# Will this change to a Trainium2 kernel pass its check?

The kernel runs 3 model parts in a row (falcon3, mt5d, qwen306) on the 8 cores of one Trainium2 chip. It is written with Tile and Bass and kept as a source tree under src/, which a build step joins into one file. The check builds it, runs it in the instruction-level simulator with the race detector on, and compares the outputs with a reference. The source before the change passes.

## The change

~~~diff
--- a/src/mt5d/ffn.py
+++ b/src/mt5d/ffn.py
@@ -5,7 +5,7 @@
 from src.mt5d.config import DIM, HALVES
 def gain(k, n):
     return k.c.col("mt5d_g_m").unsqueeze(3).to_broadcast([128, 3, 2, n])
-def first(k):
+def first(k, behind):
     p, c = k.m, k.c
     b, u, o = k.bank[1], k.bank[2], k.bank[7]
     split = "p (r m) n -> p r m n"
@@ -19,23 +19,17 @@
     h = k.V.up(k.dve.tensor_tensor(p.l_h[:].rearrange(split, m=2), p.l_x[:].rearrange(split, m=2), gain(k, 16), ALU.mult))
     k.P.wait(sq)
     for i in range(6):
-        mm = k.pe.matmul(k.bank[0][0:16, 0:1], p.l_sq[:, i, :], c.ones[:, 0:1], start=i == 0, stop=i == 5)
-    col = p.small[0:16, 16:17]
-    _, ready = norms.power(k, col, k.bank[0][0:16, 0:1], DIM, k.P.up(mm))
+        mm = k.pe.matmul(k.bank[0][:, 0:16], c.ones[:], p.l_sq[:, i, :], start=i == 0, stop=i == 5)
+    ready = norms.rsqrt(k, p.l_r[:], k.bank[0][:, 0:16], DIM, k.P.up(mm))
+    behind()
     k.P.wait(h, *p.w_in["gate"], *p.w_in["up"])
     for n, w in enumerate(t[:, :, 128 * m:128 * m + 128] for t in (p.gate, p.up) for m in range(2)):
         for j in range(6):
             mm = k.pe.matmul(u[:, 16 * n:16 * n + 16], w[:, j, :], p.l_h[:, j, :], start=n == 0 and j == 0, stop=j == 5, skip_group_check=True)
-    k.A.wait(k.P.up(mm))
-    taken = k.A.up(k.act.copy(p.l_u[:], u[:, 0:64]))
-    k.V.wait(ready)
-    diag = k.V.up(k.dve.tensor_scalar(p.diag[0:16, 0, 0:16], c.ident_f[0:16, 0:16], col, None, ALU.mult))
-    k.P.wait(diag)
-    mm = k.P.up(k.pe.matmul(k.bank[3][:, 0:16], c.ones_f[0:16, :], p.diag[0:16, 0, 0:16], start=True, stop=True))
-    k.V.wait(mm, taken)
+    k.V.wait(k.P.up(mm), ready)
     four = "p (i n) -> p i n"
-    r = k.bank[3][:, 0:16].unsqueeze(1).to_broadcast([128, 4, 16])
-    k.A.wait(k.V.up(k.dve.tensor_tensor(p.l_g[:].rearrange(four, i=4), p.l_u[:].rearrange(four, i=4), r, ALU.mult)))
+    r = p.l_r[:].unsqueeze(1).to_broadcast([128, 4, 16])
+    k.A.wait(k.V.up(k.dve.tensor_tensor(p.l_g[:].rearrange(four, i=4), u[:, 0:64].rearrange(four, i=4), r, ALU.mult)))
     k.V.wait(k.A.up(k.act.activation(p.l_act[:], p.l_g[:, 0:32], ACT.Gelu_apprx_tanh)))
     hid = k.V.up(k.dve.tensor_tensor(p.l_hid[:].rearrange("p m n -> p (m n)"), p.l_act[:], p.l_g[:, 32:64], ALU.mult))
     k.P.wait(hid, *p.w_in["down"])
--- a/src/mt5d/load.py
+++ b/src/mt5d/load.py
@@ -17,11 +17,11 @@
     dst = getattr(k.m, "w" + name)
     src = k.ins["mt5d_w_" + name][:, ds(k.head * 128, 128)].rearrange("(p kt) n -> p kt n", kt=6)
     k.m.w_in["w" + name] = [k.w.load(dst, dst[:], src)]
-def attentions(k):
-    for n in ("q", "k", "v", "cq"):
-        head_columns(k, n)
+def source(k):
     memory(k)
     memory_columns(k, "ck")
     memory_columns(k, "cv")
-    plain(k, "wo", "w_o")
+def heads(k):
+    for n in ("q", "k", "v", "cq"):
+        head_columns(k, n)
 
--- a/src/mt5d/plan.py
+++ b/src/mt5d/plan.py
@@ -1,11 +1,11 @@
 from src.common.arena import BF16, F32
-from src.common.stages import F_DOWN, F_DOWN2, F_FFN, F_FFN2, F_FRONT, M_CO, M_CROSS, M_FFN, M_MID, M_OUT, M_QKV, M_SELF, Q_ATT, Q_FFN, Q_OUT, Q_QKV
+from src.common.stages import F_DOWN, F_DOWN2, F_FFN, F_FFN2, F_FRONT, F_WO2, M_CO, M_CROSS, M_FFN, M_MID, M_OUT, M_QKV, M_SELF, Q_ATT, Q_FFN, Q_OUT, Q_QKV
 class Plan:
     def __init__(self, a):
         self.w_in = {}
-        A = a.region("A", 24, 15)
-        self.mem = A.take("m_mem", [128, 5, 768], BF16, (F_FFN, M_CROSS))
-        self.memT = A.take("m_memT", [128, 6, 640], BF16, (F_DOWN, M_CROSS))
+        C = a.region("C", 16)
+        self.mem = C.take("m_mem", [128, 5, 768], BF16, (F_FRONT, F_WO2))
+        self.memT = C.take("m_memT", [128, 6, 640], BF16, (F_FRONT, F_WO2))
         A = a.region("A", 0, 24)
         self.wo = A.take("m_wo", [128, 6, 768], BF16, (F_FFN, M_CROSS))
         self.wco = A.take("m_wco", [128, 6, 768], BF16, (M_QKV, M_FFN))
@@ -31,7 +31,7 @@
         self.hid = B.take("m_hid", [128, 2, 192], BF16, (M_FFN, Q_FFN))
         self.l_x = B.take("m_l_x", [128, 6, 16], F32, (M_FFN, M_FFN))
         self.l_sq, self.l_h = (B.take("m_l_" + n, [128, 6, 16], BF16, (M_FFN, M_FFN)) for n in ("sq", "h"))
-        self.l_u, self.l_g = (B.take("m_l_" + n, [128, 64], F32, (M_FFN, M_FFN)) for n in "ug")
+        self.l_r, self.l_g = (B.take("m_l_" + n, [128, w], F32, (M_FFN, M_FFN)) for n, w in (("r", 16), ("g", 64)))
         self.l_act = B.take("m_l_act", [128, 32], F32, (M_FFN, M_FFN))
         self.l_hid = B.take("m_l_hid", [128, 2, 16], BF16, (M_FFN, M_FFN))
         self.g = [B.take(f"m_g{i}", [128, 2, 192], F32, (M_FFN, Q_FFN)) for i in range(2)]
--- a/src/qwen306/plan.py
+++ b/src/qwen306/plan.py
@@ -1,12 +1,12 @@
 from src.common.arena import BF16, F32
-from src.common.stages import F_FFN2, M_CO, M_FFN, M_OUT, Q_ATT, Q_FFN, Q_OUT, Q_QKV
+from src.common.stages import F_FFN2, M_CO, M_FFN, M_OUT, M_SELF, Q_ATT, Q_FFN, Q_OUT, Q_QKV
 class Plan:
     def __init__(self, a):
         self.w_in = {}
         B = a.region("B1")
         self.v_past = B.take("q_v_past", [128, 16, 4, 128], BF16, (F_FFN2 + 1, Q_ATT))
         self.k_rows = B.take("q_k_rows", [128, 16, 4, 128], BF16, (F_FFN2 + 1, Q_QKV))
-        self.kT = a.region("A", 24).take("q_kT", [128, 16, 512], BF16, (M_CO, Q_ATT))
+        self.kT = a.region("A", 24).take("q_kT", [128, 16, 512], BF16, (M_SELF, Q_ATT))
         C = a.region("C")
         self.gate, self.up = (C.take("q_" + n, [128, 8, 384], BF16, (M_FFN, Q_FFN)) for n in ("gate", "up"))
         self.sum1 = a.region("X").take("q_sum1", [128, 8, 128], BF16, (M_CO, Q_OUT))
--- a/src/schedule.py
+++ b/src/schedule.py
@@ -27,7 +27,7 @@
         k.sp_rank = k.sp.partition_id()
         k.head = k.sp_rank % m_config.ACTIVE
         load.wo(k)
-        load.gate_up(k, 0, "gate")
+        m_load.source(k)
         k.c.make_rest(k)
         front.run(k)
     attention.send(k, 0)
@@ -37,18 +37,21 @@
     with Section(k):
         k.c.turn_cols(k, k.bank[6])
         front.own_x(k)
-        warm(k, 4, 11)
+        memory.turn(k, range(5), (0, 4, 7, 2, 5))
     for t in range(2):
         with Section(k):
             if t == 0:
                 k.w.hold_sent(p.mix[1])
+                load.gate_up(k, 0, "gate")
                 load.gate_up(k, 0, "up", 0, 1)
             wo.run(k, t)
         wo.send(k, t)
     with Section(k):
         wo.squares(k)
         wo.residual(k)
-        warm(k, 4, 14)
+        memory.keys(k, (4, 7))
+        memory.values(k, 3, 0, 4, k.A, k.act.copy)
+        memory.values(k, 6, 4, 5, k.V, k.dve.tensor_copy)
     wo.send_squares(k)
     wo.send_residual(k)
     with Section(k):
@@ -64,7 +67,9 @@
         ffn.finish(k, lambda: tables(k, SILU))
         down.first(k)
         down.product(k, (4, 5))
-        m_load.attentions(k)
+        m_load.heads(k)
+        load.down(k, 1, 4)
+        m_load.plain(k, "wo", "w_o")
     down.send(k)
 def mt5d(k):
     p = k.m
@@ -72,20 +77,19 @@
         qkv.gained(k, ("wq", "wk", "wv"), "mt5d_g_a")
         qkv.gained(k, ("wcq",), "mt5d_g_c")
         down.others(k, 6)
+        down.product(k, (6,))
     with Section(k):
         tables(k, LN_EXP)
         p.norm.square(p.y0[:], reduce.add_up(k, 0, 4))
-        memory.turn(k, (0, 1), (7, 0))
+        down.product(k, (8,), by_dve=True)
     qkv.send(k)
     with Section(k):
         k.w.hold(p.norm.factors(k.bank[5]))
-        load.down(k, 1, 4)
-        memory.turn(k, (2, 3, 4), (1, 2, 3))
+        q_load.keys(k, 0, 8)
+        down.product(k, (9,))
     qkv.send_factors(k)
     with Section(k):
-        memory.keys(k, (4, 7))
-        memory.values(k, 6, 0, 4, k.A, k.act.copy)
-        memory.values(k, 2, 4, 5, k.V, k.dve.tensor_copy)
+        down.product(k, (7, 10))
     with Section(k):
         m_attention.run(k)
         k.w.hold(p.mix_in)
@@ -93,10 +97,11 @@
         m_load.paired(k, "gate", "w_gate")
         m_load.paired(k, "up", "w_up")
         m_load.plain(k, "down", "w_down")
-        q_load.keys(k, 0, 8)
+        load.down(k, 2, 4)
     m_attention.send(k, 0)
     with Section(k):
-        down.product(k, (6, 7, 8, 9))
+        k.turner.run(k, 10, (0, 1, 2, 5))
+        down.product(k, (11,))
         reduce.copy(k)
         q_attention.zeros(k)
         q_qkv.gains(k)
@@ -105,15 +110,14 @@
         k.w.hold(p.mix_in)
         q_load.front(k, "q")
         q_load.front(k, "kv")
-        load.down(k, 2, 4)
+        q_load.values(k, 0, 2)
     m_attention.send(k, 1)
     with Section(k):
-        tables(k, GELU)
-        down.product(k, (10, 11))
         k.turner.run(k, 6, (4, 5, 6))
+        down.product(k, (12, 13))
     with Section(k):
-        k.w.hold(m_ffn.first(k))
-        q_load.values(k, 0, 8)
+        k.w.hold(m_ffn.first(k, lambda: tables(k, GELU)))
+        q_load.values(k, 2, 8)
     m_ffn.send_next(k)
     with Section(k):
         m_ffn.stream(k, (4, 5, 6), 0, 3)
@@ -125,7 +129,6 @@
     with Section(k):
         tables(k, LN_EXP)
         q_load.rest(k)
-        k.turner.run(k, 10, (0, 1, 2))
     with Section(k):
         q_qkv.take_x(k, 4)
         warm(k, 7, 4)
@@ -140,7 +143,7 @@
     with Section(k):
         k.w.hold_sent(p.part[0])
         q_load.plain(k, "down", "w_down")
-        down.product(k, (12, 13, 14, 15))
+        down.product(k, (14, 15))
     down.send_rest(k, 160, 368)
     with Section(k):
         m_reduce.run(k, (4, 5))
~~~

## Review

The diff moves calls between sections of src/schedule.py, moves the memory tiles to region C and lets q_kT begin at M_SELF. This look starts from the diff's hunks in src/schedule.py: in which section do the moved calls stand, and what stands around them?

~~~text
$ cat -n src/schedule.py | sed -n '1,80p'
1	from src.common.consts import Consts
2	from src.common.exchange import Exchange
3	from src.common.kernel import Kernel
4	from src.common.lines import Section
5	from src.common.norms import Columns
6	from src.common.warm import warm
7	from src.falcon3 import attention, down, ffn, front, load, plan, reduce, wo
8	from src.mt5d import attention as m_attention, config as m_config, cross, ffn as m_ffn, load as m_load, memory, plan as m_plan, qkv, reduce as m_reduce
9	from src.qwen306 import attention as q_attention, cache, config as q_config, ffn as q_ffn, load as q_load, plan as q_plan, qkv as q_qkv
10	LN_EXP, SILU, GELU = "natural_log_exp_and_others", "silu_and_others", "gelu_apprx_tanh_and_others"
11	def tables(k, name):
12	    k.act.preload_act_table_set(name)
13	def falcon3(k):
14	    p = k.f
15	    with Section(k):
16	        tables(k, LN_EXP)
17	        k.w.depth = 6
18	        load.x(k)
19	        k.c.make(k)
20	        load.gain(k)
21	        load.turn_rows(k)
22	        k.c.load(k)
23	        k.rank = k.pool.partition_id()
24	        load.own_x(k)
25	        k.c.load_core(k)
26	        load.qkv(k)
27	        k.sp_rank = k.sp.partition_id()
28	        k.head = k.sp_rank % m_config.ACTIVE
29	        load.wo(k)
30	        load.gate_up(k, 0, "gate")
31	        k.c.make_rest(k)
32	        front.run(k)
33	    attention.send(k, 0)
34	    with Section(k):
35	        attention.second(k)
36	    attention.send(k, 1)
37	    with Section(k):
38	        k.c.turn_cols(k, k.bank[6])
39	        front.own_x(k)
40	        warm(k, 4, 11)
41	    for t in range(2):
42	        with Section(k):
43	            if t == 0:
44	                k.w.hold_sent(p.mix[1])
45	                load.gate_up(k, 0, "up", 0, 1)
46	            wo.run(k, t)
47	        wo.send(k, t)
48	    with Section(k):
49	        wo.squares(k)
50	        wo.residual(k)
51	        warm(k, 4, 14)
52	    wo.send_squares(k)
53	    wo.send_residual(k)
54	    with Section(k):
55	        k.w.hold_sent(p.x1g[1])
56	        k.w.depth = 4
57	        load.gate_up(k, 0, "up", 1, 2)
58	        load.gate_up(k, 1)
59	        ffn.start(k)
60	        for group in (2, 3):
61	            load.gate_up(k, group)
62	        load.down(k, 0, 4)
63	        k.w.depth = 6
64	        ffn.finish(k, lambda: tables(k, SILU))
65	        down.first(k)
66	        down.product(k, (4, 5))
67	        m_load.attentions(k)
68	    down.send(k)
69	def mt5d(k):
70	    p = k.m
71	    with Section(k):
72	        qkv.gained(k, ("wq", "wk", "wv"), "mt5d_g_a")
73	        qkv.gained(k, ("wcq",), "mt5d_g_c")
74	        down.others(k, 6)
75	    with Section(k):
76	        tables(k, LN_EXP)
77	        p.norm.square(p.y0[:], reduce.add_up(k, 0, 4))
78	        memory.turn(k, (0, 1), (7, 0))
79	    qkv.send(k)
80	    with Section(k):
~~~

Lines 15 to 80 place load.gate_up(k, 0, "gate") in the first section and memory.turn beside qkv before the change; the diff puts both in falcon3 sections. The stages were not shown. This look reads on in src/schedule.py from the diff: where are the turner.run, down.product, q_load.values and load.down calls, and which calls come after them?

~~~text
$ cat -n src/schedule.py | sed -n '80,159p'
80	    with Section(k):
81	        k.w.hold(p.norm.factors(k.bank[5]))
82	        load.down(k, 1, 4)
83	        memory.turn(k, (2, 3, 4), (1, 2, 3))
84	    qkv.send_factors(k)
85	    with Section(k):
86	        memory.keys(k, (4, 7))
87	        memory.values(k, 6, 0, 4, k.A, k.act.copy)
88	        memory.values(k, 2, 4, 5, k.V, k.dve.tensor_copy)
89	    with Section(k):
90	        m_attention.run(k)
91	        k.w.hold(p.mix_in)
92	        m_load.plain(k, "wco", "w_co")
93	        m_load.paired(k, "gate", "w_gate")
94	        m_load.paired(k, "up", "w_up")
95	        m_load.plain(k, "down", "w_down")
96	        q_load.keys(k, 0, 8)
97	    m_attention.send(k, 0)
98	    with Section(k):
99	        down.product(k, (6, 7, 8, 9))
100	        reduce.copy(k)
101	        q_attention.zeros(k)
102	        q_qkv.gains(k)
103	    with Section(k):
104	        cross.run(k)
105	        k.w.hold(p.mix_in)
106	        q_load.front(k, "q")
107	        q_load.front(k, "kv")
108	        load.down(k, 2, 4)
109	    m_attention.send(k, 1)
110	    with Section(k):
111	        tables(k, GELU)
112	        down.product(k, (10, 11))
113	        k.turner.run(k, 6, (4, 5, 6))
114	    with Section(k):
115	        k.w.hold(m_ffn.first(k))
116	        q_load.values(k, 0, 8)
117	    m_ffn.send_next(k)
118	    with Section(k):
119	        m_ffn.stream(k, (4, 5, 6), 0, 3)
120	        m_ffn.rest(k, (4, 5, 6))
121	    m_ffn.send(k)
122	    down.send_rest(k, 0, 160)
123	def qwen306(k):
124	    p = k.q
125	    with Section(k):
126	        tables(k, LN_EXP)
127	        q_load.rest(k)
128	        k.turner.run(k, 10, (0, 1, 2))
129	    with Section(k):
130	        q_qkv.take_x(k, 4)
131	        warm(k, 7, 4)
132	        q_qkv.run(k, 4, 5, 6, 3)
133	        warm(k, 7, 5)
134	        q_attention.scores(k, 4, 5, 6)
135	        warm(k, 7, 7)
136	        q_attention.turned(k, 4, 5, 6)
137	        q_attention.mixed(k, 4)
138	        q_ffn.parts(k, p.wo, p.mix, 2, 2, p.part[0], p.mix_in, p.w_in["wo"])
139	    q_ffn.send(k, p.sum1, p.part[0])
140	    with Section(k):
141	        k.w.hold_sent(p.part[0])
142	        q_load.plain(k, "down", "w_down")
143	        down.product(k, (12, 13, 14, 15))
144	    down.send_rest(k, 160, 368)
145	    with Section(k):
146	        m_reduce.run(k, (4, 5))
147	    y1_in = m_reduce.send(k)
148	    with Section(k):
149	        p.x_in = q_ffn.total(k, p.sum1, 5, p.x, p.x0)
150	        p.norm.begin(p.x[:], "qwen306_g_m", p.x_in, p.h)
151	        warm(k, 7, 3)
152	        factor = p.norm.factors(k.bank[6])
153	        tables(k, SILU)
154	    with Section(k):
155	        hid = q_ffn.hidden(k, factor, 0)
156	    with Section(k):
157	        q_ffn.parts(k, p.down, p.hid, 3, 2, p.part[1], hid, p.w_in["down"])
158	        warm(k, 7, 8)
159	    sum2_in = k.x.to_first(p.sum2[:], lambda r: p.sum2[:, r, :], p.part[1][:])
~~~

Lines 85 to 128 show that k.turner.run(k, 10, (0, 1, 2)) stood after all the mt5d sections, and the diff moves it between the two attentions, with banks (0, 1, 2, 5). This look follows the name turner from there: where is it made, and which lines use it or name down.product and by_dve?

~~~text
$ grep -rnE 'turner|by_dve|def product|down_in|kT\b|k_rows|v_past' src
src/schedule.py:113:        k.turner.run(k, 6, (4, 5, 6))
src/schedule.py:128:        k.turner.run(k, 10, (0, 1, 2))
src/schedule.py:178:    k.turner = cache.Turner(k)
src/qwen306/plan.py:7:        self.v_past = B.take("q_v_past", [128, 16, 4, 128], BF16, (F_FFN2 + 1, Q_ATT))
src/qwen306/plan.py:8:        self.k_rows = B.take("q_k_rows", [128, 16, 4, 128], BF16, (F_FFN2 + 1, Q_QKV))
src/qwen306/plan.py:9:        self.kT = a.region("A", 24).take("q_kT", [128, 16, 512], BF16, (M_CO, Q_ATT))
src/qwen306/attention.py:17:            mm = k.pe.matmul(b[32 * j:32 * j + 32, :], p.qpad[:, 4 * j + i, :], p.kT[:, 4 * j + i, :], start=i == 0, stop=i == 3)
src/qwen306/attention.py:49:        k.P.wait(p.w_in["v_past"][i // 2])
src/qwen306/attention.py:51:            mm = k.pe.matmul(o[:, 2 * i:2 * i + 2], p.v_past[:, i, t, :], p.pT[:, t, 2 * i:2 * i + 2], start=False, stop=t == 3, skip_group_check=True)
src/qwen306/cache.py:11:            k.P.wait(free.get(bank), p.w_in["k_rows"][b // 2])
src/qwen306/cache.py:13:                full = k.pe.transpose(ps[:, 128 * t:128 * t + 128], p.k_rows[:, b, t, :], k.c.ident[:])
src/qwen306/cache.py:16:            free[bank] = line.up(copy(p.kT[:, b, :], ps[:, 0:512]))
src/qwen306/load.py:15:    past(k, "k_rows", "qwen306_k_past", lo, hi)
src/qwen306/load.py:20:    past(k, "v_past", "qwen306_v_past", lo, hi)
src/common/shards.py:14:        "qwen306_k_past": (None, ALL, None, None), "qwen306_v_past": (None, ALL, None, None),
src/mt5d/qkv.py:14:def product(k, w, b, at=0):
src/mt5d/out.py:2:def product(k, out, w, mix, tiles, lo, n, first=True):
src/falcon3/down.py:3:def move(k, i, b, full, by_dve=False):
src/falcon3/down.py:5:    line, copy = (k.V, k.dve.tensor_copy) if i % 2 or by_dve else (k.A, k.act.copy)
src/falcon3/down.py:14:    k.P.wait(p.hid_in[j], p.down_in[part][j])
src/falcon3/down.py:33:def product(k, tiles, by_dve=False):
src/falcon3/down.py:39:        move(k, i, k.bank[i % 4], k.P.up(mm), by_dve)
src/falcon3/plan.py:16:        self.down_in = [[], [], []]
src/falcon3/load.py:49:        p.down_in[part] += n * [k.w.load(p.down[part], p.down[part][:, j:j + n, :], src[:, j:j + n, :])]
~~~

The turner is a cache.Turner (src/schedule.py line 178), its k_rows wait and kT copies stand at src/qwen306/cache.py lines 11 to 16, and down.product and by_dve stand in src/falcon3/down.py. This look follows that hit in cache.py: what does a run wait for per bank, and does it wait for a bank's earlier readers outside it?

~~~text
$ cat -n src/qwen306/cache.py | sed -n '1,30p'
1	from src.common.arena import BF16
2	class Turner:
3	    def __init__(self, k):
4	        self.next = 0
5	    def run(self, k, count, banks):
6	        p, free = k.q, {}
7	        for i in range(count):
8	            b, bank = self.next, banks[i % len(banks)]
9	            self.next += 1
10	            ps = k.bank[bank].bitcast(BF16)
11	            k.P.wait(free.get(bank), p.w_in["k_rows"][b // 2])
12	            for t in range(4):
13	                full = k.pe.transpose(ps[:, 128 * t:128 * t + 128], p.k_rows[:, b, t, :], k.c.ident[:])
14	            line, copy = (k.A, k.act.copy) if b % 5 in (1, 3) else (k.V, k.dve.tensor_copy)
15	            line.wait(k.P.up(full))
16	            free[bank] = line.up(copy(p.kT[:, b, :], ps[:, 0:512]))
17	        return list(free.values())
~~~

The grep pointed to down.product at line 33 of src/falcon3/down.py, which moves tile i from bank i % 4, and to the down_in wait at line 14. This look follows it: which guards order the reuse of a bank by the products that the diff splits, and which part of the down weights does each tile need?

~~~text
$ cat -n src/falcon3/down.py | sed -n '1,60p'
1	from src.common.tokens import pairs
2	from src.falcon3.config import DOWN, MT5
3	def move(k, i, b, full, by_dve=False):
4	    p = k.f
5	    line, copy = (k.V, k.dve.tensor_copy) if i % 2 or by_dve else (k.A, k.act.copy)
6	    line.wait(full)
7	    for at, n in ((0, 24), (24, 8)) if i >= MT5 else ((0, 24),):
8	        src = b[:, 8 * at:8 * at + 8 * n].rearrange("p (s n) -> p s n", s=8)
9	        last = copy(p.part[1][:, :, 32 * (i - MT5) + at:32 * (i - MT5) + at + n] if i >= MT5 else p.part[0][:, :, 24 * i:24 * i + 24], src)
10	    p.bank_free[i % 4] = line.up(last)
11	def matmul(k, i, j):
12	    p, n = k.f, 256 if i >= MT5 else 192
13	    part = next(g for g in range(3) if i < DOWN[g + 1])
14	    k.P.wait(p.hid_in[j], p.down_in[part][j])
15	    return k.pe.matmul(k.bank[i % 4][:, 0:n], p.down[part][:, j, pairs(i - DOWN[part])], p.hid[:, j, 0:n], start=j == 0, stop=j == 7)
16	def others(k, bank):
17	    p, b = k.f, k.bank[bank]
18	    for i in range(MT5):
19	        for j in range(8):
20	            mm = k.pe.matmul(b[:, 64 * i:64 * i + 64], p.down[0][:, j, pairs(i)], p.hid[:, j, 192:256], start=i == 0 and j == 0, stop=j == 7,
21	                             skip_group_check=True)
22	    k.A.wait(k.P.up(mm))
23	    out = p.part[1][:, :, 320:368].rearrange("p s (i n) -> p s i n", i=MT5)
24	    k.A.up(k.act.copy(out, b[:, 0:384].rearrange("p (i s n) -> p s i n", i=MT5, s=8)))
25	def first(k):
26	    p = k.f
27	    k.P.wait(*(p.bank_free[i] for i in range(4)))
28	    for j in range(8):
29	        for i in range(4):
30	            mm = matmul(k, i, j)
31	            if j == 7:
32	                move(k, i, k.bank[i], k.P.up(mm))
33	def product(k, tiles, by_dve=False):
34	    p = k.f
35	    for i in tiles:
36	        k.P.wait(p.bank_free[i % 4])
37	        for j in range(8):
38	            mm = matmul(k, i, j)
39	        move(k, i, k.bank[i % 4], k.P.up(mm), by_dve)
40	def send(k):
41	    k.x.scatter(k.f.part_in[0][:], k.f.part[0][:], "R p S f -> S p R f")
42	def send_rest(k, lo, hi):
43	    k.x.scatter(k.f.part_in[1][:, :, lo:hi], k.f.part[1][:, :, lo:hi], "R p S f -> S p R f")
~~~

Lines 6 to 17 of cache.py start with an empty free map; down.py line 10 records bank_free for i % 4 alone, and product waits on it at line 36. The hazard so far is that banks 0 to 7 are shared across sections. From the Section name in src/schedule.py: what does a Section order between engines?

~~~text
$ cat -n src/common/lines.py | sed -n '1,80p'
1	class Counter:
2	    def __init__(self, k, name):
3	        self.k, self.sem, self.n, self.base, self.clocks = k, k.tc.alloc_semaphore(name), 0, 0, {}
4	        k.counters.append(self)
5	    def up(self, ins, by=1, line=None):
6	        ins.then_inc(self.sem, by)
7	        self.n += by
8	        self.clocks[self.n] = dict(line.seen)
9	        return self, self.n
10	def implies(mark, other):
11	    (who, n), (c, m) = mark, other
12	    return n >= m if who is c else who.clocks[n].get(c, 0) >= m
13	class Line(Counter):
14	    def __init__(self, k, eng, name):
15	        super().__init__(k, name)
16	        self.eng, self.seen, self.name, self.open = eng, {}, name, set()
17	    def up(self, ins):
18	        mark = super().up(ins, 1, self)
19	        for touched in self.open:
20	            self.k.section.touch(mark, *touched)
21	        self.open = set()
22	        return mark
23	    def wait(self, *marks):
24	        for m in marks:
25	            if m is None:
26	                continue
27	            who, n = m
28	            if n > who.base and n > self.seen.get(who, 0):
29	                self.eng.wait_ge(who.sem, n - who.base)
30	                for c, v in (*who.clocks[n].items(), (who, n)):
31	                    self.seen[c] = max(v, self.seen.get(c, 0))
32	class Engine:
33	    def __init__(self, line):
34	        self.line = line
35	    def __getattr__(self, name):
36	        method, line = getattr(self.line.eng, name), self.line
37	        def call(*args, **kw):
38	            named = (("out" if i == 0 else "", a) for i, a in enumerate(args))
39	            for key, a in (*named, *kw.items()):
40	                if hasattr(a, "tensor"):
41	                    line.open.add((a.tensor.name, key in ("out", "accum_out")))
42	            return method(*args, **kw)
43	        return call
44	class Section:
45	    def __init__(self, k):
46	        self.k, self.done, self.last = k, {}, {}
47	    def __enter__(self):
48	        for c in self.k.counters:
49	            c.base = c.n
50	        self.body = self.k.tc.tile_critical(done=self.done)
51	        self.body.__enter__()
52	        self.k.section = self
53	        return self
54	    def touch(self, mark, name, writes):
55	        who, n = mark
56	        self.last.setdefault((name, writes), {})[who] = n
57	    def marks(self, name):
58	        found = dict(self.last.get((name, True), {}))
59	        if not (found and name in self.k.arena.constants):
60	            for who, n in self.last.get((name, False), {}).items():
61	                found[who] = max(n, found.get(who, 0))
62	        found = list(found.items())
63	        return [m for m in found if not any(implies(o, m) for o in found if o is not m)]
64	    def __exit__(self, *exc):
65	        if exc[0] is None:
66	            for c in self.k.counters:
67	                if c.n > c.base:
68	                    self.done[c.sem, c.n - c.base] = []
69	                assert not getattr(c, "open", None), f"{c.name}: no mark behind the uses of {c.open}"
70	            for name in dict.fromkeys(name for name, _ in self.last):
71	                for who, n in self.marks(name):
72	                    self.done.setdefault((who.sem, n - who.base), []).append(self.k.arena.tensors[name][:])
73	        self.k.section = None
74	        return self.body.__exit__(*exc)
~~~

The diff moves m_mem and m_memT to region C at F_FRONT to F_WO2 and q_kT in region A to M_SELF. This look searches the region, stage and DOWN definitions: which tiles lie in regions C and A, at which offsets and for which stages?

~~~text
$ grep -rnE 'region\(|[ABCX]\.take|^[A-Z_, 0-9]+ = |^(DOWN|MT5)|F_WO2' src
src/schedule.py:10:LN_EXP, SILU, GELU = "natural_log_exp_and_others", "silu_and_others", "gelu_apprx_tanh_and_others"
src/qwen306/config.py:1:EPS = 1e-6
src/qwen306/config.py:2:DIM, TILES = 1024, 8
src/qwen306/config.py:3:SEQ = 16
src/qwen306/config.py:4:HEAD = 128
src/qwen306/config.py:5:SCALE = 0.088388348
src/qwen306/plan.py:6:        B = a.region("B1")
src/qwen306/plan.py:7:        self.v_past = B.take("q_v_past", [128, 16, 4, 128], BF16, (F_FFN2 + 1, Q_ATT))
src/qwen306/plan.py:8:        self.k_rows = B.take("q_k_rows", [128, 16, 4, 128], BF16, (F_FFN2 + 1, Q_QKV))
src/qwen306/plan.py:9:        self.kT = a.region("A", 24).take("q_kT", [128, 16, 512], BF16, (M_CO, Q_ATT))
src/qwen306/plan.py:10:        C = a.region("C")
src/qwen306/plan.py:11:        self.gate, self.up = (C.take("q_" + n, [128, 8, 384], BF16, (M_FFN, Q_FFN)) for n in ("gate", "up"))
src/qwen306/plan.py:12:        self.sum1 = a.region("X").take("q_sum1", [128, 8, 128], BF16, (M_CO, Q_OUT))
src/qwen306/plan.py:13:        self.sum2 = a.region("B0", 29.5).take("q_sum2", [128, 8, 128], BF16, (M_CO, Q_OUT))
src/qwen306/plan.py:14:        A = a.region("A")
src/qwen306/plan.py:15:        self.wq = A.take("q_wq", [128, 8, 256], BF16, (M_CO, Q_OUT))
src/qwen306/plan.py:16:        self.wk = A.take("q_wk", [128, 8, 128], BF16, (M_CO, Q_OUT))
src/qwen306/plan.py:17:        self.wv = A.take("q_wv", [128, 8, 128], BF16, (M_CO, Q_OUT))
src/qwen306/plan.py:18:        self.wo = A.take("q_wo", [128, 2, 1024], BF16, (M_OUT, Q_OUT))
src/qwen306/plan.py:19:        self.down = A.take("q_down", [128, 3, 1024], BF16, (M_OUT, Q_OUT))
src/qwen306/plan.py:20:        E = a.region("E", 0, 8)
src/qwen306/plan.py:44:        S = a.region("S", 13, 5)
src/common/stages.py:1:F_FRONT, F_ATT, F_WO, F_WO2, F_FFN, F_FFN2, F_DOWN, F_DOWN2 = range(8)
src/common/stages.py:2:M_QKV, M_SELF, M_MID, M_CROSS, M_CO, M_FFN, M_OUT = range(8, 15)
src/common/stages.py:3:Q_QKV, Q_ATT, Q_WO, Q_FFN, Q_OUT = range(15, 20)
src/common/stages.py:4:END = 20
src/common/arena.py:2:KIB = 1024
src/common/arena.py:3:REGIONS = {"K": 7, "A": 48, "B0": 32, "B1": 32, "C": 32, "D": 15, "E": 18, "S": 21, "X": 2.5}
src/common/arena.py:4:F32, BF16 = mybir.dt.float32, mybir.dt.bfloat16
src/common/arena.py:5:SIZE = {F32: 4, BF16: 2}
src/common/arena.py:29:    def region(self, name, at=0.0, size=None):
src/common/stream.py:2:DEPTH = 6
src/common/consts.py:5:NEG = -1.0e30
src/common/consts.py:6:LIFE = (F_FRONT, END)
src/common/consts.py:7:EPS = 1.0e-6
src/common/consts.py:8:ROWS = (("falcon3_g_m", 1), ("mt5d_g_a", 3), ("mt5d_g_c", 3), ("mt5d_g_m", 3), ("qwen306_g_a", 4), ("qwen306_g_m", 4))
src/common/consts.py:9:R = 18
src/common/consts.py:16:        region = k.arena.region("K")
src/common/exchange.py:3:ARMS = 128
src/common/shards.py:1:ALL = ("core_a", "core_b", "hbm")
(130 lines in all)
~~~

Section lines 47 to 74 restart each counter's base and hand the touched tensors to tile_critical as done marks, so inside a section of this kernel explicit waits order bank reuse between engines. The grep showed q_kT at A from 24 and q_gate and q_up in C, but was cut. This look opens the diff's mt5d plan: who lies in A and C, and where?

~~~text
$ cat -n src/mt5d/plan.py | sed -n '1,45p'
1	from src.common.arena import BF16, F32
2	from src.common.stages import F_DOWN, F_DOWN2, F_FFN, F_FFN2, F_FRONT, M_CO, M_CROSS, M_FFN, M_MID, M_OUT, M_QKV, M_SELF, Q_ATT, Q_FFN, Q_OUT, Q_QKV
3	class Plan:
4	    def __init__(self, a):
5	        self.w_in = {}
6	        A = a.region("A", 24, 15)
7	        self.mem = A.take("m_mem", [128, 5, 768], BF16, (F_FFN, M_CROSS))
8	        self.memT = A.take("m_memT", [128, 6, 640], BF16, (F_DOWN, M_CROSS))
9	        A = a.region("A", 0, 24)
10	        self.wo = A.take("m_wo", [128, 6, 768], BF16, (F_FFN, M_CROSS))
11	        self.wco = A.take("m_wco", [128, 6, 768], BF16, (M_QKV, M_FFN))
12	        self.x = A.take("m_x", [128, 6, 192], F32, (M_MID, Q_FFN))
13	        self.sq = a.region("A", 45.75).take("m_sq", [128, 6, 192], BF16, (M_MID, M_FFN))
14	        self.h = a.region("E", 8).take("m_h", [128, 6, 192], BF16, (M_MID, Q_FFN))
15	        D = a.region("D")
16	        for n in ("wck", "wcv", "wq", "wk", "wv", "wcq"):
17	            setattr(self, n, D.take("m_" + n, [128, 6, 128], BF16, (F_FRONT, M_CROSS)))
18	        self.ck = D.take("m_ck", [128, 640], BF16, (F_FRONT, M_CROSS))
19	        self.cv = D.take("m_cv", [128, 5, 128], BF16, (F_FRONT, M_CROSS))
20	        B = a.region("B0")
21	        self.gate = B.take("m_gate", [128, 6, 256], BF16, (F_FFN2, Q_FFN))
22	        self.up = B.take("m_up", [128, 6, 256], BF16, (F_FFN2, Q_FFN))
23	        self.down = B.take("m_down", [128, 2, 768], BF16, (F_FFN2, Q_FFN))
24	        self.y0_all = B.take("m_y0_all", [128, 8, 144], BF16, (M_QKV, M_CROSS))
25	        self.r_all = B.take("m_r_all", [128, 8, 24], F32, (M_QKV, M_FFN))
26	        self.mix_all = [t.take(f"m_mix_all{i}", [128, 8, 192], BF16, (M_SELF, M_FFN)) for i, t in enumerate((B, D))]
27	        self.part_in = B.take("m_part_in", [128, 8, 144], BF16, (M_FFN, Q_OUT))
28	        self.next_in = B.take("m_next_in", [128, 8, 96], BF16, (M_FFN, Q_QKV))
29	        self.part = B.take("m_part", [128, 8, 6, 24], BF16, (M_SELF, Q_OUT))
30	        self.next = B.take("m_next", [128, 6, 16], BF16, (M_FFN, Q_ATT))
31	        self.hid = B.take("m_hid", [128, 2, 192], BF16, (M_FFN, Q_FFN))
32	        self.l_x = B.take("m_l_x", [128, 6, 16], F32, (M_FFN, M_FFN))
33	        self.l_sq, self.l_h = (B.take("m_l_" + n, [128, 6, 16], BF16, (M_FFN, M_FFN)) for n in ("sq", "h"))
34	        self.l_u, self.l_g = (B.take("m_l_" + n, [128, 64], F32, (M_FFN, M_FFN)) for n in "ug")
35	        self.l_act = B.take("m_l_act", [128, 32], F32, (M_FFN, M_FFN))
36	        self.l_hid = B.take("m_l_hid", [128, 2, 16], BF16, (M_FFN, M_FFN))
37	        self.g = [B.take(f"m_g{i}", [128, 2, 192], F32, (M_FFN, Q_FFN)) for i in range(2)]
38	        self.act = [B.take(f"m_act{i}", [128, 192], F32, (M_FFN, Q_FFN)) for i in range(2)]
39	        S = a.region("S", 4, 4)
40	        live = (F_DOWN2, Q_FFN)
41	        self.y0 = S.take("m_y0", [128, 6, 24], BF16, live)
42	        self.ysq = S.take("m_ysq", [128, 6, 24], BF16, live)
43	        self.r = S.take("m_r", [128, 24], F32, live)
44	        self.small = S.take("m_small", [128, 24], F32, live)
45	        self.qk = S.take("m_qk", [128, 2, 192], BF16, live)
~~~

This look follows the down parts and part tiles of down.py to the falcon3 plan, for the move of m_mem and m_memT into C at offset 16: which falcon3 tiles lie in C from F_FRONT to F_WO2 and in A from M_SELF, and where do the down parts lie and until when?

~~~text
$ cat -n src/falcon3/plan.py | sed -n '1,60p'
1	from src.common.arena import BF16, F32
2	from src.falcon3.config import DOWN
3	from src.common.stages import F_ATT, F_DOWN, F_FFN, F_FFN2, F_FRONT, F_WO, F_WO2, M_CO, M_FFN, M_MID, M_OUT, M_QKV, M_SELF, Q_FFN, Q_OUT
4	EARLY = (F_FRONT, F_FRONT)
5	class Plan:
6	    def __init__(self, a):
7	        self.ffn_in = {}
8	        A = a.region("A")
9	        self.x_rows = A.take("f_x_rows", [128, 2, 2048], BF16, EARLY)
10	        self.xT = A.take("f_xT", [128, 16, 256], BF16, EARLY)
11	        self.wq, self.wk, self.wv = (A.take(f"f_w{n}", [128, 16, 256], BF16, EARLY) for n in "qkv")
12	        self.wo = A.take("f_wo", [128, 16, 256], BF16, (F_FRONT, F_WO2))
13	        B = a.region("B0"), a.region("B1")
14	        self.gate, self.up = ([r.take(f"f_{n}{g}", [128, 4, 1024], BF16, (F_FRONT, F_FFN)) for g in range(4)] for r, n in zip(B, ("gate", "up")))
15	        C = a.region("C")
16	        self.down_in = [[], [], []]
17	        self.down = [C.take(f"f_down{i}", [128, 8, 128 * (DOWN[i + 1] - DOWN[i])], BF16, (F_FFN, M_CO)) for i in range(3)]
18	        self.x_gained = a.region("C").take("f_x_gained", [128, 2, 256], F32, (F_FRONT, F_WO2))
19	        E = a.region("E")
20	        self.mix_all = [E.take(f"f_mix_all{t}", [128, 8, 256], BF16, (F_ATT, F_WO2)) for t in range(2)]
21	        self.x1_all = [E.take(f"f_x1_all{t}", [128, 8, 256], BF16, (F_WO, F_FFN2)) for t in range(2)]
22	        self.x1_own = E.take("f_x1_own", [128, 8, 64], BF16, (F_WO2, Q_FFN))
23	        self.ssq_all = E.take("f_ssq_all", [8, 256], F32, (F_WO, F_FFN))
24	        self.part_in = [a.region(r, at).take(f"f_part_in{i}", [128, 8, n], BF16, live) for i, (r, at, n, live) in enumerate((
25	            ("E", 0, 144, (F_DOWN, M_QKV)), ("A", 40, 368, (M_CO, Q_FFN))))]
26	        self.part = [a.region("E", 8 + 2.25 * i).take(f"f_part{i}", [128, 8, n], BF16, (F_DOWN, last)) for i, (n, last) in enumerate((
27	            (144, M_SELF), (368, Q_FFN)))]
28	        self.junk = a.region("E", 8).take("f_junk", [128, 2048], BF16, EARLY)
29	        S = a.region("S", 0, 8)
30	        self.q, self.k, self.v = (S.take(f"f_{n}", [128, 2, 256], BF16, (F_FRONT, F_ATT)) for n in "qkv")
31	        self.mix = [S.take(f"f_mix{t}", [128, 256], BF16, (F_ATT, F_WO2)) for t in range(2)]
32	        self.x_ownT = S.take("f_x_ownT", [128, 2, 256], BF16, (F_FRONT, F_WO2))
33	        self.rbc = S.take("f_rbc", [128, 256], F32, (F_FRONT, F_FFN2))
34	        self.small = S.take("f_small", [128, 16], F32, (F_FRONT, F_FFN))
35	        F = a.region("S", 8, 9)
36	        self.t1, self.t2 = (F.take(f"f_t{i}", [128, 2, 256], F32, EARLY) for i in (1, 2))
37	        self.tables = F.take("f_tables", [128, 2, 256], F32, EARLY)
38	        self.cos_rows, self.sin_rows = (F.take(f"f_{n}_rows", [128, 2, 128], BF16, EARLY) for n in ("cos", "sin"))
39	        self.diag = F.take("f_diag", [128, 2, 128], F32, EARLY)
40	        self.gain, self.gain_raw = F.take("f_gain", [128, 16], F32, EARLY), F.take("f_gain_raw", [128, 16], BF16, EARLY)
41	        W = a.region("S", 8, 8)
42	        self.x1f = [W.take(f"f_x1f{t}", [128, 2, 128], F32, (F_WO, F_FFN)) for t in range(2)]
43	        self.x1g = [W.take(f"f_x1g{t}", [128, 256], BF16, (F_WO, F_FFN)) for t in range(2)]
44	        self.sq = [W.take(f"f_sq{t}", [128, 256], BF16, (F_WO, F_WO2)) for t in range(2)]
45	        self.x1b = W.take("f_x1b", [128, 8, 64], BF16, (F_WO, F_FFN))
46	        self.ssq = W.take("f_ssq", [1, 256], F32, (F_WO, F_FFN))
47	        self.diag2 = W.take("f_diag2", [128, 2, 128], F32, (F_WO, F_FFN))
48	        T = a.region("S", 17, 4)
49	        self.p = [T.take(f"f_p{t}", [128, 256], BF16, (F_ATT, F_ATT)) for t in range(2)]
50	        self.pT = [T.take(f"f_pT{t}", [128, 2, 128], BF16, (F_ATT, F_ATT)) for t in range(2)]
51	        self.plain = a.region("S", 20).take("f_plain", [128, 2, 256], BF16, EARLY)
52	        self.x_own = a.region("S", 19).take("f_x_own", [128, 2, 256], BF16, (F_FRONT, F_ATT))
53	        self.hid = a.region("S", 0).take("f_hid", [128, 8, 256], BF16, (F_FFN, M_CO))
54	        self.act = [a.region("S", 4 + 3 * t).take(f"f_act{t}", [128, 256], F32, (F_FFN, F_FFN2)) for t in range(2)]
55	        self.glu = [a.region("S", 16 + 2 * t).take(f"f_glu{t}", [128, 2, 256], F32, (F_FFN, F_FFN2)) for t in range(2)]
56	        Y = a.region("S", 8, 5)
57	        self.y0T = Y.take("f_y0T", [128, 16, 32], BF16, (F_DOWN, Q_OUT))
58	        self.y0r = Y.take("f_y0r", [32, 2048], BF16, (M_OUT, Q_OUT))
~~~

The diff calls memory.turn with five banks beside front.own_x, and memory.keys and values with banks 4, 7, 3 and 6 beside wo.squares and wo.residual. This look opens the memory functions: which banks, engines and waits do they use?

~~~text
$ cat -n src/mt5d/memory.py | sed -n '1,60p'
1	from src.common.arena import BF16
2	def turn(k, tiles, banks):
3	    p, c = k.m, k.c
4	    k.P.wait(*p.w_in["mem"])
5	    for t, bank in zip(tiles, banks):
6	        b = k.bank[bank].bitcast(BF16)
7	        for j in range(6):
8	            full = k.pe.transpose(b[:, 128 * j:128 * j + 128], p.mem[:, t, j::6], c.ident[:])
9	        line, copy = (k.A, k.act.copy) if t % 2 else (k.V, k.dve.tensor_copy)
10	        line.wait(k.P.up(full))
11	        p.memT_in.append(line.up(copy(p.memT[:, :, 128 * t:128 * t + 128], b[:, 0:768].rearrange("p (j n) -> p j n", j=6))))
12	def keys(k, banks):
13	    p = k.m
14	    k.P.wait(*p.memT_in, *p.w_in["wck"])
15	    for bank, lo, hi, line, copy in ((banks[0], 0, 512, k.V, k.dve.tensor_copy), (banks[1], 512, 640, k.A, k.act.copy)):
16	        b = k.bank[bank]
17	        for j in range(6):
18	            mm = k.pe.matmul(b[:, 0:hi - lo], p.wck[:, j, :], p.memT[:, j, lo:hi], start=j == 0, stop=j == 5)
19	        line.wait(k.P.up(mm))
20	        line.up(copy(p.ck[:, lo:hi], b[:, 0:hi - lo]))
21	def values(k, bank, lo, hi, line, copy):
22	    p, b = k.m, k.bank[bank]
23	    k.P.wait(*p.memT_in, *p.w_in["wcv"])
24	    for t in range(lo, hi):
25	        for j in range(6):
26	            mm = k.pe.matmul(b[:, 128 * (t - lo):128 * (t - lo) + 128], p.memT[:, j, 128 * t:128 * t + 128], p.wcv[:, j, :],
27	                             start=t == lo and j == 0, stop=j == 5, skip_group_check=True)
28	    line.wait(k.P.up(mm))
29	    p.cv_in.append(line.up(copy(p.cv[:, lo:hi, :], b[:, 0:128 * (hi - lo)].rearrange("p (t n) -> p t n", n=128))))
~~~

Plan lines put q_kT at A 24 (16 KiB) and f_part_in1 at A 40, and down parts in C; memory.turn uses a bank per tile. Which part tile 10 reads by DOWN in matmul is open, yet load.down(k, 2, 4) now stands after it; add_up(k, 0, 4) precedes product 8. What are DOWN and the banks in the files of src/falcon3?

~~~text
$ grep -rnE '\bDOWN\b|\bMT5\b|bank\[|\bbank\b|def (add_up|square|factors|rsqrt|own_x|squares|residual|gained|gains|copy|zeros)' src/falcon3
src/falcon3/down.py:2:from src.falcon3.config import DOWN, MT5
src/falcon3/down.py:7:    for at, n in ((0, 24), (24, 8)) if i >= MT5 else ((0, 24),):
src/falcon3/down.py:9:        last = copy(p.part[1][:, :, 32 * (i - MT5) + at:32 * (i - MT5) + at + n] if i >= MT5 else p.part[0][:, :, 24 * i:24 * i + 24], src)
src/falcon3/down.py:12:    p, n = k.f, 256 if i >= MT5 else 192
src/falcon3/down.py:13:    part = next(g for g in range(3) if i < DOWN[g + 1])
src/falcon3/down.py:15:    return k.pe.matmul(k.bank[i % 4][:, 0:n], p.down[part][:, j, pairs(i - DOWN[part])], p.hid[:, j, 0:n], start=j == 0, stop=j == 7)
src/falcon3/down.py:16:def others(k, bank):
src/falcon3/down.py:17:    p, b = k.f, k.bank[bank]
src/falcon3/down.py:18:    for i in range(MT5):
src/falcon3/down.py:23:    out = p.part[1][:, :, 320:368].rearrange("p s (i n) -> p s i n", i=MT5)
src/falcon3/down.py:24:    k.A.up(k.act.copy(out, b[:, 0:384].rearrange("p (i s n) -> p s i n", i=MT5, s=8)))
src/falcon3/down.py:32:                move(k, i, k.bank[i], k.P.up(mm))
src/falcon3/down.py:39:        move(k, i, k.bank[i % 4], k.P.up(mm), by_dve)
src/falcon3/reduce.py:3:from src.falcon3.config import MT5, OUT
src/falcon3/reduce.py:4:def add_up(k, i, bank):
src/falcon3/reduce.py:5:    p, b = k.f, k.bank[bank]
src/falcon3/reduce.py:8:        k.V.wait(added(k, b[:, 0:144], lambda s: p.part_in[0][:, s, :], x1[:, 0:MT5, 0:24]))
src/falcon3/reduce.py:10:    added(k, b[:, 0:320], lambda s: p.part_in[1][:, s, 0:320], x1[:, MT5:OUT, :])
src/falcon3/reduce.py:11:    k.V.wait(added(k, b[:, 320:368], lambda s: p.part_in[1][:, s, 320:368], x1[:, 0:MT5, 24:32], first=False))
src/falcon3/reduce.py:12:    k.dve.tensor_copy(p.y0T[:, MT5:OUT, :], b[:, 0:320].rearrange("p (i n) -> p i n", n=32))
src/falcon3/reduce.py:13:    return k.V.up(k.dve.tensor_copy(p.y0T[:, 0:MT5, 24:32], b[:, 320:368].rearrange("p (i n) -> p i n", n=8)))
src/falcon3/reduce.py:14:def copy(k):
src/falcon3/reduce.py:15:    k.G.up(k.pool.tensor_copy(k.f.y0T[:, 0:MT5, 0:24], k.m.y0[:]))
src/falcon3/reduce.py:20:        b = k.bank[banks[h]].bitcast(BF16)
src/falcon3/config.py:5:MT5 = 6
src/falcon3/config.py:6:DOWN = (0, 6, 12, 16)
src/falcon3/front.py:12:        b = k.bank[q].bitcast(BF16)
src/falcon3/front.py:29:def own_x(k):
src/falcon3/front.py:31:    b = k.bank[3].bitcast(BF16)
src/falcon3/front.py:49:    b = k.bank[6].bitcast(BF16)
src/falcon3/front.py:60:    p.rbc_in = [norms.across(k, p.rbc[:, 128 * t:128 * t + 128], p.small[:, t:t + 1], p.diag, k.bank[bank], t, p.factors_in)
src/falcon3/front.py:61:                for t, bank in enumerate((7, 2))]
src/falcon3/front.py:67:def project(k, name, bank, h):
src/falcon3/front.py:74:            mm = k.pe.matmul(k.bank[bank][:, 256 * m:256 * m + 256], w[:, j, 128 * m:128 * m + 128], p.xT[:, j, :],
src/falcon3/front.py:81:        mm = k.pe.matmul(k.bank[6 + t][:, 0:256], p.xT[:, j, 128 * t:128 * t + 128], p.wv[:, j, :], start=j == 0, stop=j == 15)
src/falcon3/front.py:86:    p.v_in.append(k.A.up(k.act.activation(p.v[:, t, :], k.bank[6 + t][:, 0:256], ACT.Copy, scale=p.small[:, t:t + 1])))
src/falcon3/front.py:87:def turn(k, bank, out, full, tables, ready, t, line, eng):
src/falcon3/front.py:89:    b = k.bank[bank][:].rearrange("p (h n) -> p h n", h=2)[:, :, half]
src/falcon3/plan.py:2:from src.falcon3.config import DOWN
src/falcon3/plan.py:17:        self.down = [C.take(f"f_down{i}", [128, 8, 128 * (DOWN[i + 1] - DOWN[i])], BF16, (F_FFN, M_CO)) for i in range(3)]
(55 lines in all)
~~~

DOWN is (0, 6, 12, 16), so tiles 10 and 11 need part 1 and tiles 12 and 13 part 2; own_x takes bank 3. Still open are the banks of wo.squares and wo.residual, norm.square, norms.rsqrt, and whether q_load's past, now entered twice for values, keeps its w_in list. Which lines in src show these?

~~~text
$ grep -rnE 'def (past|squares|residual|square|power|rsqrt|values|factors|begin)\b|w_in\[?\(?\.?(name|setdefault|get)|w_in\[name|setdefault|(falcon3|wo).*k\.bank|sq.*bank\[|bank\[(4|7|3|6|2)( \+ t)?\]|bank\[t|bank\[[0-9] [+-]|in zip\(.*bank|past\(' src
src/schedule.py:38:        k.c.turn_cols(k, k.bank[6])
src/schedule.py:152:        factor = p.norm.factors(k.bank[6])
src/qwen306/load.py:4:    k.q.w_in[name] = [k.w.load(dst, dst[:].rearrange("p (c m) n -> p c (m n)", m=2), src)]
src/qwen306/load.py:7:    k.q.w_in[name] = [k.w.load(dst, dst[:], k.ins["qwen306_" + source].rearrange("(k p) n -> p k n", p=128))]
src/qwen306/load.py:8:def past(k, name, source, lo, hi):
src/qwen306/load.py:13:        k.q.w_in.setdefault(name, []).append(mark)
src/qwen306/load.py:15:    past(k, "k_rows", "qwen306_k_past", lo, hi)
src/qwen306/load.py:19:def values(k, lo, hi):
src/qwen306/load.py:20:    past(k, "v_past", "qwen306_v_past", lo, hi)
src/common/lines.py:56:        self.last.setdefault((name, writes), {})[who] = n
src/common/lines.py:72:                    self.done.setdefault((who.sem, n - who.base), []).append(self.k.arena.tensors[name][:])
src/common/norms.py:3:def rsqrt(k, out, total, dim, after):
src/common/norms.py:7:def power(k, out, total, dim, after):
src/common/norms.py:24:    def begin(self, x, gain, after, out):
src/common/norms.py:32:    def square(self, x, after):
src/common/norms.py:46:    def factors(self, bank, column=None):
src/common/norms.py:49:        done = rsqrt(k, self.factor[:], bank[:, 0:n], self.dim, mark)
src/common/norms.py:51:            done = rsqrt(k, column, bank[0:n, 64:65], self.dim, mark)
src/mt5d/cross.py:21:def squares(k, i, x_in):
src/mt5d/cross.py:51:    last = k.V.up(k.dve.reduce_max(m2, k.bank[3 + g][:, 0:128], X))
src/mt5d/cross.py:61:    return softmax.exps(k, p.cp[g][:, 512:640], k.bank[3 + g][:, 0:128], m, scale, ready)
src/mt5d/cross.py:67:    side, marks, sq = out.side_by_side(k.bank[7], 48), [], []
src/mt5d/cross.py:73:    q(k, 0, k.bank[6], range(4))
src/mt5d/cross.py:76:    q_in = k.P.up(q(k, 0, k.bank[6], (4, 5)))
src/mt5d/cross.py:80:    q_in = k.A.up(k.act.activation(p.qk[:, 0, 0:128], k.bank[6][:, 0:128], ACT.Copy, scale=SCALE))
src/mt5d/cross.py:81:    factor = norms.rsqrt(k, p.small[:, R:R + 1], k.bank[5][:, 0:1], DIM, sums(k, 0, k.bank[5], sq))
src/mt5d/cross.py:88:    q_in = k.P.up(q(k, 1, k.bank[7], range(6)))
src/mt5d/cross.py:90:    q_in = k.V.up(k.dve.tensor_scalar(p.qk[:, 0, 128:192], k.bank[7][:, 0:64], SCALE, None, ALU.mult))
src/mt5d/memory.py:5:    for t, bank in zip(tiles, banks):
src/mt5d/memory.py:21:def values(k, bank, lo, hi, line, copy):
src/mt5d/attention.py:10:        k.pe.matmul(k.bank[3 + g][:, 0:128], c.ident[:], c.causal[:], start=True, stop=True)
src/mt5d/attention.py:15:    b = k.bank[3 + g]
src/mt5d/attention.py:23:    rows = k.bank[3 + g][:, 0:KEYS[g]]
src/mt5d/ffn.py:10:    b, u, o = k.bank[1], k.bank[2], k.bank[7]
src/mt5d/ffn.py:34:    mm = k.P.up(k.pe.matmul(k.bank[3][:, 0:16], c.ones_f[0:16, :], p.diag[0:16, 0, 0:16], start=True, stop=True))
src/mt5d/ffn.py:37:    r = k.bank[3][:, 0:16].unsqueeze(1).to_broadcast([128, 4, 16])
src/mt5d/load.py:4:    k.m.w_in[name] = [k.w.load(dst, dst[:], k.ins["mt5d_" + source].rearrange("(k p) n -> p k n", p=128))]
src/mt5d/load.py:8:    k.m.w_in[name] = [k.w.load(dst, dst[:].rearrange("p (c m) n -> p c (m n)", m=2), src)]
src/mt5d/qkv.py:29:    p.vT_in = factored(k, p.vT[:].unsqueeze(1), k.bank[1], 1, product(k, p.wv, k.bank[1]))
src/mt5d/qkv.py:32:    b = k.bank[6].bitcast(BF16)
(56 lines in all)
~~~

The last grep showed that past appends to its w_in list (src/qwen306/load.py line 13), so values in two calls keeps its marks. It did not show the banks of wo.squares, wo.residual and norm.square, or the body of rsqrt; those stay open. Is the changed kernel accepted by the check with these risks weighed?

## Verdict

1. The change moves the memory loads from the last to the first falcon3 section, moves memory turns, keys and values into falcon3, spreads the down products, turns Qwen keys earlier and shortens m_ffn.first.
2. Before, sections ordered many of these bank uses. A Section restarts the bases and gives touched tensors as done marks (lines.py 47-74); inside one, explicit waits decide.
3. Turner's free map starts empty (cache.py 6). The run of ten takes banks 0, 1, 2, 5 and product 11 takes 3; the run of six takes 4, 5, 6 and products 12, 13 take 0, 1. Both sets are disjoint. The runs add up to 16.
4. DOWN is (0, 6, 12, 16): tiles 6 to 11 need part 1, loaded in the last falcon3 section; 12 and 13 need part 2, loaded before them. Products 7 and 10 take banks 3 and 2.
5. m_mem and m_memT take 7.5 KiB each from C 16 and end at F_WO2; the down parts begin at F_FFN, and f_x_gained takes 2 KiB at C 0. kT takes A 24 to 40, part_in1 starts at 40, and the mt5d tiles there end by 24, except m_sq at 45.75, where part_in1 ends.
6. memory.turn uses five different banks; own_x uses 3 and turn_cols 6. The split value loads append their marks.
7. Open: the banks of wo.squares and wo.residual against 4, 7, 3, 6, of norm.square against 0, and rsqrt's body. A clash in wo weighs most; it is likely absent.

Forecast: passes.

## The check

~~~text
tile_stack_falcon3_mt5d_qwen306.py: 41 modules, 1854 lines
Relative error of output 0 in the simulator: 4.505e-03
Relative error of output 1 in the simulator: 7.476e-03
Relative error of output 2 in the simulator: 7.299e-03
1 passed
~~~

## What the pass rests on

The check passed on the changed kernel; the output does not show why, and the wo, norm.square and rsqrt questions stay unread. The bank choice of the moved Turner run is tested here: does the kernel still pass when its fourth bank is 3, the bank of down tile 11 in the same section?

The moved Turner run of ten uses banks 0, 1, 2 and 5, while product 11 behind it uses bank 3. This disjoint choice replaces a wait, because bank_free[3] dates from an earlier section and Turner does not update it. With bank 3 in place of 5, the transposes of b = 7 end in bank 3 and the Vector line copies them to kT; the waits for b = 8 and 9 cover the copies of b = 4 and 5. The matmuls of tile 11 should then overwrite bank 3 without an order behind the b = 7 copy.

~~~diff
--- a/src/schedule.py
+++ b/src/schedule.py
@@ -100,7 +100,7 @@
         load.down(k, 2, 4)
     m_attention.send(k, 0)
     with Section(k):
-        k.turner.run(k, 10, (0, 1, 2, 5))
+        k.turner.run(k, 10, (0, 1, 2, 3))
         down.product(k, (11,))
         reduce.copy(k)
         q_attention.zeros(k)
~~~

The build should succeed and the run should stop with a RaceCondition of the race detector on PSUM bank 3, between the tile 11 matmul on the tensor engine and the Vector copy of b = 7 into kT.

~~~text
tile_stack_falcon3_mt5d_qwen306.py: 41 modules, 1854 lines
E   concourse.bass_interp.WorkerRaceCondition: Worker process crashed during simulation: 1 (exit code 1), 2 (exit code 1), 3 (exit code 1), 4 (exit code 1), 6 (exit code 1), 7 (exit code 1), 8 (exit code 1)
E   Worker 1 raised bass_rust.PsumBankConflict: PSUM bank conflict (core 0): PE WRITE(bank3) and the earlier DVE READ(bank3) both use PSUM bank 3, partitions 0-31, and nothing orders them: the earlier instruction is DVE instruction #106 and engine PE is only synchronized with DVE instructions through #105. Two engines may not access one 2048-byte PSUM bank within the same 32-partition quadrant at the same time, reads included and whether or not their bytes overlap (here partitions 0-127 on DVE and 0-127 on PE): the bank is one single-ported RAM per partition and the hardware does not arbitrate. On trn2 the NEFF runs to completion and NRT reports TRAINIUM_NC_ERROR_TYPE_PSUM_COLLISION (NRT_EXEC_COMPLETED_WITH_ERR, code 1004), a colliding read can return corrupted data and a colliding Activation or DVE write is mostly dropped; measured for every pairing of a PE write, an Activation read or write and a DVE read or write in one block, clean across quadrants and across banks. Order the two with a semaphore wait, or put them on different banks. (neuron-cc's scheduler fences such pairs, in a
E   Prior Instruction I-2068 : DVE TensorCopy wait:S[act]>=50 out=[dt.bfloat16@timed_kernel/q_kT_239_set+3584:[[8192, 128], [1, 512]]] in=[dt.bfloat16@bank3_set:[[1024, 128], [1, 512]]]  update:S[dve]++1 layer=timed_kernel
E   Current Instruction I-2083 :  PE Matmult out=[dt.float32@bank3_set:[[512, 128], [1, 256]]] in=[dt.bfloat16@timed_kernel/f_hid_168_set:[[2048, 128], [1, 256]], dt.bfloat16@timed_kernel/f_down1_123_set+513:[[6144, 128], [2, 128]]] start_tensor_calc=True stop_tensor_calc=False tile_size=(128, 128) tile_position=(0, 0)  layer=timed_kernel
E   Prior READ AP: PhysicalAccessPattern(ap=[[1024, 128], [1, 512]], offset=0, dtype=dt.bfloat16, dynamic_ap_info=None, memref='bank3', memsetref='bank3_set', shape_register=None, bass_ap=None)
E   Current WRITE AP: PhysicalAccessPattern(ap=[[512, 128], [1, 256]], offset=0, dtype=dt.float32, dynamic_ap_info=None, memref='bank3', memsetref='bank3_set', shape_register=None, bass_ap=None)
E   Prior Instruction Traceback:
E     File "test_sim_stack_falcon3_mt5d_qwen306.py", line 1161, in test_tile_stack_falcon3_mt5d_qwen306
E       _rtest()
E     File "test_sim_stack_falcon3_mt5d_qwen306.py", line 867, in test_tile_stack_falcon3_mt5d_qwen306
E       _ret = tile_stack_falcon3_mt5d_qwen306_kernel(tc, ins, outs)
E     File "src/main.py:6, in tile_stack_falcon3_mt5d_qwen306_kernel
E       schedule__run(tc, ins, outs)
E     File "src/schedule.py:186, in schedule__run
E       schedule__mt5d(k)
E     File "src/schedule.py:103, in schedule__mt5d
E       k.turner.run(k, 10, (0, 1, 2, 3))
E     File "src/qwen306/cache.py:16, in run
E       free[bank] = line.up(copy(p.kT[:, b, :], ps[:, 0:512]))
E     File "src/common/lines.py:42, in call
E       return method(*args, **kw)
E   Current Instruction Traceback:
E     File "test_sim_stack_falcon3_mt5d_qwen306.py", line 1161, in test_tile_stack_falcon3_mt5d_qwen306
E       _rtest()
E     File "test_sim_stack_falcon3_mt5d_qwen306.py", line 867, in test_tile_stack_falcon3_mt5d_qwen306
E       _ret = tile_stack_falcon3_mt5d_qwen306_kernel(tc, ins, outs)
E     File "src/main.py:6, in tile_stack_falcon3_mt5d_qwen306_kernel
E       schedule__run(tc, ins, outs)
E     File "src/schedule.py:186, in schedule__run
E       schedule__mt5d(k)
E     File "src/schedule.py:104, in schedule__mt5d
E       falcon3_down__product(k, (11,))
E     File "src/falcon3/down.py:38, in falcon3_down__product
E       mm = falcon3_down__matmul(k, i, j)
E     File "src/falcon3/down.py:15, in falcon3_down__matmul
E       return k.pe.matmul(k.bank[i % 4][:, 0:n], p.down[part][:, j, common_tokens__pairs(i - falcon3_config__DOWN[part])], p.hid[:, j, 0:n], start=j == 0, stop=j == 7)
E     File "src/common/lines.py:42, in call
E       return method(*args, **kw)
E   (The other workers' errors are in this exception's `raised`, and on stderr.)
1 failed
~~~

## Why

In the changed src/schedule.py the Turner run of ten uses PSUM banks 0, 1, 2 and 5, and down tile 11 behind it uses bank 3. Turner keeps its marks in a local map (src/qwen306/cache.py) and never updates bank_free, on which down.product waits. With bank 3 in place of 5 as the only change, PE's tile 11 matmul met the DVE copy of b = 7 into q_kT with nothing ordering them, and the run failed with PsumBankConflict. That isolates this bank choice; the runs do not isolate the moved memory tiles, the loads or the shortened m_ffn.first. Where a Turner run and down products shared a section, disjoint banks held in both passing versions, and the shared bank 3 failed because no wait before the tile 11 matmul covered Turner's last copy from that bank.

Read before the verdict: src/schedule.py:1-80, src/schedule.py:80-159, src/qwen306/cache.py:1-30, src/falcon3/down.py:1-60, src/common/lines.py:1-80, src/mt5d/plan.py:1-45, src/falcon3/plan.py:1-60, src/mt5d/memory.py:1-60.
